# Will this change to a Trainium2 kernel pass its check?

The kernel runs 3 model parts in a row (gemma, jetmoe, whisper) on the 8 cores of one Trainium2 chip. It is written with Tile and Bass and kept as a source tree under src/, which a build step joins into one file. The check builds it, runs it in the instruction-level simulator with the race detector on, and compares the outputs with a reference. The source before the change passes.

## The change

~~~diff
--- a/src/common/plan.py
+++ b/src/common/plan.py
@@ -67,8 +67,8 @@
     "temp": _on("temp", 0, 3584),
     "w_mid": _on("slot5", 0, 18432),
     "w_up": _on("slot7", 0, 18432),
-    "w_down": _on("slot3", 0, 18432),
-    "memT": _on("slot9", 0, 16384),
+    "w_down": _on("slot9", 0, 16384),
+    "memT": _on("slot3", 0, 18432),
     "kv": _on("routed", 0, 16384),
     "land": _on("slot0", 0, 16384),
     "small": _on("slot2", 0, 8192),
@@ -132,6 +132,7 @@
         "self_pT": 6,
         "self_mix": 5,
         "memT": (0, 1),
+        "kv_beside_sums": (4, 1),
         "kv": (2, 3, 4),
         "kv_last": (6, 7),
         "columns": (5, 6),
--- a/src/jetmoe/config.py
+++ b/src/jetmoe/config.py
@@ -43,7 +43,9 @@
     + [(r, 4, 10, 6) for r in range(10, 22, 4)]
 )
 COMPLETE = (7, 9, 12, 12)
-SEND_BEHIND = 2 * N_PIECES + COMPLETE[1]
+FIRST = COMPLETE[1] + 1
+URGENT = 2 * N_PIECES + FIRST
+SEND_BEHIND = URGENT - 1
 def input_shard_spec():
     return {
         "w_gate": (EIGHT, None, None),
--- a/src/jetmoe/down.py
+++ b/src/jetmoe/down.py
@@ -3,7 +3,7 @@
 from src.common.steps import critical, step
 from src.common.types import ACT, BF16, DVE, N_CORES, P, ts
 from src.jetmoe.config import (
-    COMPLETE, CUT_BANKS, DOWN, DOWN_BANKS, GROUPS, LAST, NF, N_BANKS, N_GROUPS, N_PIECES, PER_BANK, SEND_BEHIND, SUMS, TB,
+    COMPLETE, CUT_BANKS, DOWN, DOWN_BANKS, FIRST, GROUPS, LAST, NF, N_BANKS, N_GROUPS, N_PIECES, PER_BANK, SEND_BEHIND, SUMS, TB,
     TURN_BANKS, WIN, in_batch,
 )
 from src.jetmoe.routed import slots_matmul
@@ -68,7 +68,6 @@
     i, at = in_batch(g)
     src, dst = k.bank[TURN_BANKS[g][u]][:].bitcast(BF16)[:, 0:width], k.y_send[i][:, u, at : at + width]
     step(getattr(k.nc, name), [(p.turned[g], u + 1)], lambda: copy(k.nc, (DVE, ACT)[u], dst, src), p.rows[g])
-FIRST = COMPLETE[1] + 1
 SHARED_BEHIND = {n: n - 1 for n in range(1, TB + 1)}
 TURN_BEHIND = COMPLETE[0] + 2
 def piece_slots(k, first, end):
@@ -76,10 +75,12 @@
 def down_section(k, p):
     b = k.bank
     done = {
-        (p.sent, TB): [k.s_send, k.hs_all, k.wsd],
+        (p.summed, 1): piece_slots(k, 0, 2),
+        (p.summed, TB): [k.hs_all, k.wsd],
+        (p.sent, TB): [k.s_send],
         (p.rows[0], 2): [k.y_send[0], b[0], b[1]],
         (p.rows[1], 2): [k.y_send[1], b[2], b[3], b[6], b[7], k.yw, k.const.ident],
-        (p.full[1], 1): [b[4], b[5], k.hid, *piece_slots(k, 0, FIRST)],
+        (p.full[1], 1): [b[4], b[5], k.hid, *piece_slots(k, 2, FIRST)],
     }
     with critical(k, "down", done):
         for n in range(FIRST):
--- a/src/jetmoe/order.py
+++ b/src/jetmoe/order.py
@@ -94,12 +94,12 @@
     place_send(k)
 def rows(k):
     down_section(k, k.p)
-    k.map.free("sg", "hs_all")
+    k.map.free("sg", "hs_all", "slot3", "slot4")
     shared_rows_exchange(k)
     k.arrivals = [send_rows(k, i) for i in range(LAST)]
 def last_rows(k):
     last_rows_section(k, k.p)
-    k.map.free(*(f"slot{i}" for i in range(RING)), "routed")
+    k.map.free(*(f"slot{i}" for i in range(RING) if i not in (3, 4)), "routed")
     k.arrivals.append(send_rows(k, LAST))
 def collect_first(k):
     for i in range(LAST):
--- a/src/schedule.py
+++ b/src/schedule.py
@@ -6,7 +6,7 @@
 from src.gemma.plan import place_output
 from src.gemma.order_mlp import down_tile, end as end_gemma, first_units, last_share, other_units
 from src.jetmoe.combine import store, sum_batch
-from src.jetmoe.config import D as D_JETMOE, EARLY, LAST, OWN, RING, TB, batch_columns
+from src.jetmoe.config import D as D_JETMOE, EARLY, LAST, OWN, RING, TB, URGENT, batch_columns
 from src.jetmoe.loads import load_gates, load_ring, weight_pieces
 from src.jetmoe.order import (
     begin_start, collect_first, end, fall_back, first_part, fourth_part, gate_projection, gather, last_rows, last_sums,
@@ -16,12 +16,12 @@
 from src.jetmoe.plan import add_slots, place_gates, place_last_bank, place_ring
 from src.jetmoe.route import load_slots_in_use
 from src.whisper.config import D as D_WHISPER
-from src.whisper.loads import load_first, load_second
+from src.whisper.loads import load_first, load_keys, load_second
 from src.whisper.order import (
-    background, before_x, first_norm, first_residual, mix, mlp_half as whisper_mlp, queries, scores, second_residual,
+    before_x, first_keys, first_norm, first_residual, mix, mlp_half as whisper_mlp, queries, scores, second_residual,
     self_attention, spread_vectors,
 )
-from src.whisper.plan import open_exchange, place_first, place_late, place_middle, place_small, place_x
+from src.whisper.plan import open_exchange, place_first, place_keys, place_late, place_middle, place_small, place_x
 def early_pieces(j, end, after=None):
     first = len(j.ring.slots)
     add_slots(j, end)
@@ -79,7 +79,7 @@
     j.map.free("keep", "temp")
     place_x(w)
     gate_projection(j, w.x_landing)
-    load_ring(j, RING, None)
+    load_ring(j, RING, URGENT)
     up_projection(j)
 def jetmoe_to_whisper(j, w):
     def hand_on(k, i):
@@ -89,9 +89,13 @@
             to_everyone(k.ex, w.x_landing, slice(cols.start, cols.start + n), k.near[i][0:OWN:TB, 0, 0:n])
     rows(j)
     place_first(w)
+    place_keys(w)
+    load_keys(w)
+    load_ring(j, URGENT, None)
     load_first(w)
     w.warm = Warm(w, j.warm.zeros)
     before_x(w)
+    first_keys(w, [j.bank[b] for b in j.map.banks("turned")[0]])
     for i in range(LAST):
         sum_batch(j, i)
         hand_on(j, i)
@@ -102,7 +106,6 @@
     load_second(w, handed_on)
     open_exchange(w)
     collect_first(j)
-    background(w)
 def whisper(j, w):
     place_small(w)
     first_norm(w, lambda: last_sums(j))
--- a/src/whisper/cross_kv.py
+++ b/src/whisper/cross_kv.py
@@ -1,11 +1,19 @@
 from itertools import count
 from src.common.matmul import accumulate, affine, copy, turn
-from src.common.types import ACT, ALU, BF16, DVE, P, ts
+from src.common.types import ACT, ALU, BF16, DVE, F32, P, ts
 from src.whisper.config import HF, NF, NK
 from src.whisper.prologue import vector_units
+def borrowed(tiles):
+    def place(what, shape, dtype, turn):
+        bank, (p, *dims) = tiles[turn % len(tiles)][:], shape
+        bank = bank if dtype == F32 else bank.bitcast(dtype)
+        if len(dims) == 1:
+            return bank[0:p, 0 : dims[0]]
+        return bank[0:p, 0 : dims[0] * dims[1]].rearrange("p (a c) -> p a c", a=dims[0])
+    return place
 def transpose(k, f, half):
     def unit():
-        pt = k.map.bank("memT", [P, 5, P], BF16, turn=half)
+        pt = k.psum("memT", [P, 5, P], BF16, half)
         k.last = turn(k.nc, k.const.ident, [(pt[:, a, :], k.mem[f][:, 5 * half + a :: NK]) for a in range(5)])
         dst = k.memT[:, 5 * half : 5 * half + 5, ts(f, P)]
         return lambda: copy(k.nc, (DVE, ACT)[half], dst, pt[:])
@@ -60,9 +68,9 @@
 def reads(name, pending):
     return pending[0] == "T" and name[0] != "T" and pending[1] == name[1]
 def kv_units(k):
-    k.kv_banks, turns = "kv", count()
+    turns = count()
     def bank(shape):
-        return k.map.bank(k.kv_banks, shape, turn=next(turns))
+        return k.psum(k.kv_banks, shape, F32, next(turns))
     units = vector_units(k, bank)
     for f in range(NF):
         v = v_frames(k, f, bank)
--- a/src/whisper/loads.py
+++ b/src/whisper/loads.py
@@ -2,16 +2,19 @@
 from src.whisper.config import NK, NM
 def vectors(k):
     first = [(k.rowsA[n : n + 1], s) for n, s in enumerate(("g_a", "b_a"))]
-    first += [(k.b_qkv[:, n], "b_" + s) for n, s in enumerate("qkv")] + [(k.b_ck[:], "b_ck")]
+    first += [(k.b_qkv[:, n], "b_" + s) for n, s in enumerate("qkv")]
     norms = [(k.rowsB[n : n + 1], s) for n, s in enumerate(("g_c", "b_c", "g_m", "b_m"))]
     rest = [(k.rowsO[n : n + 1], s) for n, s in enumerate(("b_o", "b_co", "b_down"))]
     rest += [(k.b_cv[:], "b_cv"), (k.b_cq[:], "b_cq")]
-    groups = (([k.rowsA, k.b_qkv, k.b_ck], first), ([k.rowsB], norms), ([k.rowsO, k.b_cv, k.b_cq], rest))
+    groups = (([k.rowsA, k.b_qkv], first), ([k.rowsB], norms), ([k.rowsO, k.b_cv, k.b_cq], rest))
     return [Load(tiles, [(dst, as_row(k.ins[s])) for dst, s in rows]) for tiles, rows in groups]
 def halves(tiles, src):
     return [whole(tile, src[:, 5 * n : 5 * n + 5]) for n, tile in enumerate(tiles)]
 def mem(k, f):
     return whole(k.mem[f], by_tile(k.ins["mem"])[:, f])
+def load_keys(k):
+    keys = [mem(k, 0), *halves(k.w_ck, by_partition(k.ins["w_ck"])), *(mem(k, f) for f in (1, 2, 3))]
+    k.stream.section("whisper_keys", [whole(k.b_ck, as_row(k.ins["b_ck"])), *keys])
 def load_first(k):
     w_qkv = [whole(w, by_partition(k.ins["w_" + s])) for w, s in zip(k.w_qkv, "qkv")]
     k.stream.section("whisper_first", [*vectors(k), *w_qkv])
@@ -21,12 +24,9 @@
     full = Load([k.w_oO], [(k.w_oO[:, 0::2], wo[0:128]), (k.w_oO[:, 1::2], wo[192:320])])
     middle = Load([k.w_oC], [(k.w_oC[:].rearrange("p q c -> p (q c)"), mid)])
     up_bias = Load([k.b_up], [(k.b_up[:], as_row(k.ins["b_up"]))])
-    keys = [mem(k, 0), *halves(k.w_ck, by_partition(k.ins["w_ck"])), mem(k, 1), mem(k, 2)]
-    k.stream.section("whisper_second", [*keys, full, middle, mem(k, 3), up_bias], after=after, window=[(3, 3)])
-def middle_loads(k):
-    w_cq = whole(k.w_cq, by_partition(k.ins["w_cq"]))
-    groups = [mem(k, 4), w_cq, mem(k, 5)], halves(k.w_cv, by_partition(k.ins["w_cv"]))
-    return [[piece for load in group for piece in load.pieces] for group in groups]
+    loads = [mem(k, 4), full, middle, mem(k, 5), whole(k.w_cq, by_partition(k.ins["w_cq"]))]
+    values = halves(k.w_cv, by_partition(k.ins["w_cv"]))
+    k.stream.section("whisper_second", [*loads, *values, up_bias], after=after, window=[(3, 3)])
 def late_loads(k):
     ins = k.ins
     wco = ins["w_co"][:, :].rearrange("(i r) c -> r i c", r=320)
--- a/src/whisper/order.py
+++ b/src/whisper/order.py
@@ -7,9 +7,9 @@
     cross_mix, cross_norm, cross_out, cross_q, cross_q_tiles, cross_qc_tile, cross_scores, cross_softmax,
     cross_spread, cross_transpose, fold_cq, spread_cq, swap_cq,
 )
-from src.whisper.cross_kv import kv_units, reads, swap_k, swap_v
+from src.whisper.cross_kv import borrowed, kv_units, reads, swap_k, swap_v
 from src.whisper.layer_norm import ln1_normalize, ln1_transpose
-from src.whisper.loads import late_loads, middle_loads
+from src.whisper.loads import late_loads
 from src.whisper.mlp import (
     down, exchange_partials, final_residual, fold_up, gather_output, mlp, reduce_columns, store,
 )
@@ -25,16 +25,20 @@
 def spread_vectors(k):
     feature_columns(k, k.rowsA, k.lnA, k.map.bank("ln_rows", [P, NK, 2]))()
     qkv_bias(k)
-def background(k):
+def first_keys(k, banks):
+    k.kv_banks, k.psum = "kv_beside_sums", borrowed(banks)
     k.bg = Background(k, kv_units(k), reads)
-    k.late = late_loads(k)
-    k.middle = middle_loads(k)
+    k.bg.run("T00 T01 k_bias K00 T10 T11 K01 K10 K11")
+    k.bg.settle()
+    k.psum = k.map.bank
 def first_norm(k, meanwhile):
     ln1_normalize(k)
-    k.bg.run("T00 T01")
-    k.warm(3, 4)
+    k.bg.run("T20 T21")
+    k.bg.settle()
+    k.warm(2, 4)
     ln1_transpose(k)
-    meanwhile()
+    k.bg.run("K20 K21")
+    k.bg.settle()
     out = residual_columns(k)
     project_qkv(k, 0)
     project_qkv(k, 1)
@@ -42,58 +46,58 @@
     evacuate_qk(k)
     swap_c(k)
     project_qkv(k, 2)
+    meanwhile()
+    k.kv_banks = "kv"
 def self_attention(k):
-    run = k.bg.run
+    run, k.bg.loads = k.bg.run, late_loads(k)
     self_transposes(k)
     self_scores(k, 0)
     self_scores(k, 1)
     evacuate_v(k)
-    run("k_bias K00a K01a")
-    k.warm(2, 0)
+    run("T30 T31 M0")
+    k.warm(1, 0)
     self_softmax(k, 0)
     self_softmax(k, 1)
     self_mix_transpose(k, (0, 1))
     k.warm(1, 0)
     self_mix_o(k)
     gather_mix_o(k)
-    run("K00b")
+    run("K30")
     self_transposes_c(k)
-    run("T10")
+    run("T40")
     self_scores(k, 2)
-    run("T11")
+    run("T41")
     self_softmax(k, 2)
-    run("K01b T20")
+    run("K31 T50")
     self_mix_transpose(k, (2,))
     k.warm(1, 4)
     self_mix_c(k)
     gather_mix_c(k)
     row_tables(k)
     clear_middle_head(k)
-    run("K10 K11 T21")
-    k.stream.behind(k.middle[0], k.last)
+    run("T51 M2 K40")
+    k.bg.settle()
+    swap_k(k, 0, 4)
 def first_residual(k):
     run = k.bg.run
-    run("M0 own K20")
+    run("own K41")
     k.res1 = residual(k, "residual", k.xb, 4, 0, "res1")
-    o_projection(k, lambda: run("K21 T30"), lambda: run("T31"))
-    k.stream.behind(k.middle[1], k.sums_sent)
+    o_projection(k, lambda: run("K50"), lambda: run("K51"))
 def queries(k):
     bg = k.bg
-    bg.run("norms K30")
-    bg.run("T40 K31")
+    bg.run("norms M4 v_bias")
+    bg.settle()
+    swap_k(k, 4, 6)
     fold_cq(k)
-    bg.loads += k.late
-    bg.run("T41 M2")
+    bg.run("V00 V01")
     spread_cq(k)
-    bg.run("K40")
-    swap_k(k, 0, 4)
-    bg.run("T50 T51 K41")
+    bg.run("V10")
     cross_q(k)
-    bg.run("K50 K51 M4 v_bias", load=False)
+    bg.run("V11", load=False)
     swap_cq(k)
     cross_q_tiles(k)
     bg.settle()
-    swap_k(k, 4, 6)
+    swap_v(k, 0, 2)
     k.kv_banks = "kv_last"
     k.res2 = residual(k, "residual2", k.x1f, 5, 2, "res2", more=6)
 def value(k, f, load=True):
@@ -101,9 +105,6 @@
     k.bg.settle()
     swap_v(k, f, f + 1)
 def scores(k):
-    k.bg.run("V00 V01 V10 V11")
-    k.bg.settle()
-    swap_v(k, 0, 2)
     cross_scores(k, 0)
     cross_qc_tile(k)
     cross_softmax(k, 0)
--- a/src/whisper/plan.py
+++ b/src/whisper/plan.py
@@ -34,6 +34,9 @@
     k.xn = m.tile("temp", "xn", [T, D])
     k.qk = m.tile("temp", "qk", [T, 2, CW])
     k.v = m.tile("temp", "v", [T, CW])
+def place_keys(k):
+    k.memT = k.map.tile("memT", "memT", [P, NK, HF])
+    k.kn = k.map.tile("memT", "kn", [P, 2 * HF])
 def place_middle(k):
     m = k.map
     k.mem += [m.tile("w_mid", f"mem{f}", [P, D]) for f in (4, 5)]
@@ -45,8 +48,6 @@
     k.b_up = m.tile("w_up", "b_up", [1, UP])
     k.w_down = m.tile("w_down", "w_down", [P, NM, D])
     k.P = [m.tile(region, f"P{j}", [120, 2 * HF]) for j, region in enumerate(("w_up", "w_down"))]
-    k.memT = m.tile("memT", "memT", [P, NK, HF])
-    k.kn = m.tile("kv", "kn", [P, 2 * HF])
     k.vn = m.tile("kv", "vn", [P, NF, 320])
     k.kco = m.tile("kv", "kco", [P, HF])
 def place_small(k):
~~~

## Review

The change moves Whisper key loading into JetMoE's down phase and frees slot3 and slot4 earlier. Which regions does src/common/plan.py place at which offsets?

~~~text
$ cat -n src/common/plan.py | sed -n '1,80p'
1	SBUF_BYTES = 212_832
2	BANK_BYTES = 2048
3	N_BANKS = 8
4	def _stack(base, sizes):
5	    spans = {}
6	    for name, size in sizes.items():
7	        spans[name] = (base, size)
8	        base += size
9	    return spans
10	def _end(spans, name):
11	    return sum(spans[name])
12	_GEMMA = _stack(
13	    0,
14	    {
15	        "hid0": 18432,
16	        "hid1": 18432,
17	        "hid2": 18432,
18	        "hid3": 18432,
19	        "wo": 9216,
20	        "h2": 18432,
21	        "wr": 9216,
22	        "w0": 24576,
23	        "w1": 24576,
24	        "w2": 24576,
25	        "work": 22400,
26	        "keep": 4288,
27	        "gates": 256,
28	    },
29	)
30	_ALL = {"const": (_end(_GEMMA, "gates"), 1568)}
31	_GEMMA["w1_down"] = (_GEMMA["w1"][0], 8064)
32	_GEMMA["rows"] = (_GEMMA["w2"][0], 18432)
33	_GEMMA["mine"] = (_end(_GEMMA, "rows"), 4736)
34	def _slots(*places):
35	    spans = [(_GEMMA[name][0] + offset + 8192 * i, 8192) for name, offset, count in places for i in range(count)]
36	    return {f"slot{i}": span for i, span in enumerate(spans)}
37	_JETMOE = {
38	    **_slots(("w1", 8064, 2), ("wr", 0, 1), ("hid0", 0, 2), ("hid1", 0, 2), ("hid2", 0, 2), ("hid3", 0, 2)),
39	    "shared": (_GEMMA["work"][0], 16896),
40	    "early": (_GEMMA["work"][0] + 16896, 5504),
41	    "gates": _GEMMA["gates"],
42	    "route": (_GEMMA["h2"][0], 4512),
43	    "hidden": (_GEMMA["h2"][0], 3200),
44	    "zeros": (_GEMMA["wr"][0] + 8192, 1024),
45	    "hs_all": (_GEMMA["hid3"][0] + 16384, 11264),
46	    "arrive": (_GEMMA["h2"][0], 8192),
47	    "near": (_GEMMA["h2"][0] + 8192, 10240),
48	    "xT": (_GEMMA["w0"][0], 16384),
49	    "routed": (_GEMMA["w0"][0], 16384),
50	    "rows": (_GEMMA["w0"][0] + 16384, 16256),
51	    "sg": (_GEMMA["rows"][0], 14784),
52	    "temp": (_GEMMA["mine"][0], 3584),
53	    "keep": _GEMMA["keep"],
54	    "send": (_GEMMA["work"][0], 8192),
55	    "dense_a": (_GEMMA["hid3"][0] + 16384, 11264),
56	    "dense_b": (_GEMMA["rows"][0], 11264),
57	    "dense_w": (_GEMMA["h2"][0], 18432),
58	}
59	def _on(name, offset, size):
60	    return (_JETMOE[name][0] + offset, size)
61	_WHISPER = {
62	    "x": (_end(_JETMOE, "temp"), 2560),
63	    "load1": _on("sg", 0, 18432),
64	    "load2": _on("hs_all", 0, 11264),
65	    "load3": _on("shared", 8192, 8704),
66	    "keep": _on("keep", 0, 4288),
67	    "temp": _on("temp", 0, 3584),
68	    "w_mid": _on("slot5", 0, 18432),
69	    "w_up": _on("slot7", 0, 18432),
70	    "w_down": _on("slot3", 0, 18432),
71	    "memT": _on("slot9", 0, 16384),
72	    "kv": _on("routed", 0, 16384),
73	    "land": _on("slot0", 0, 16384),
74	    "small": _on("slot2", 0, 8192),
75	    "residual": _on("early", 0, 5504),
76	    "late1": _on("rows", 0, 12288),
77	    "residual2": _on("rows", 12288, 3968),
78	    "late2": _on("arrive", 0, 8192),
79	}
80	PLAN = {"all": _ALL, "gemma": _GEMMA, "jetmoe": _JETMOE, "whisper": _WHISPER}
~~~

The lines give the regions: slot3 starts at byte 0, slot4 at 8192, slot9 at 55296 and hs_all at 71680, so memT now covers 0 to 18432. The bank groups were not in these lines. Which PSUM banks belong to turned, sums, kv, kv_last, memT and the other groups?

~~~text
$ cat -n src/common/plan.py | sed -n '80,159p'
80	PLAN = {"all": _ALL, "gemma": _GEMMA, "jetmoe": _JETMOE, "whisper": _WHISPER}
81	BANKS = {
82	    "gemma": {
83	        "xT": (0, 1, 6),
84	        "k": 2,
85	        "v": 3,
86	        "q": (4, 5),
87	        "rot": 7,
88	        "scores": 6,
89	        "pT": 1,
90	        "mix": 7,
91	        "g_a2": 0,
92	        "g_m2": 2,
93	        "y": (2, 3),
94	        "row_y": 1,
95	        "row_x": 7,
96	        "row_z": 0,
97	        "sum_y": 0,
98	        "sum_x": 6,
99	        "sum_z": 0,
100	        "x1T": 0,
101	        "r2": 6,
102	        "w_gate": (4, 2),
103	        "w_up": (5, 3),
104	        "w_gate_section": (0, 2, 4),
105	        "w_up_section": (1, 3, 5),
106	        "y2": (6, 7),
107	    },
108	    "jetmoe": {
109	        "route": 5,
110	        "weigh": 4,
111	        "all": tuple(range(N_BANKS)),
112	        "x_turned": (6, 0),
113	        "shared": (0, 0, 6, 0),
114	        "shared_turned": (6, 7),
115	        "shared_rows": (6, 7),
116	        "gathered": (1, 2, 3, 4, 5, 7),
117	        "dense": (1, 2, 3, 6),
118	        "cut": ({"vector": 0, "scalar": 1}, {"vector": 2, "scalar": 3}, {"vector": 4}, {"scalar": 5}),
119	        "turned": ((6, 7), (6, 7), (6, 7), (6, 7)),
120	        "sums": ({"vector": 0, "scalar": 1}, {"vector": 2, "scalar": 3}, {"vector": 2}, {"scalar": 3}),
121	    },
122	    "whisper": {
123	        "ln_rows": 5,
124	        "b_qkv": 4,
125	        "hT": (7, 5),
126	        "x_own": 4,
127	        "qk": 6,
128	        "v": 7,
129	        "qkT": 5,
130	        "qkcT": 7,
131	        "self_scores": (6, 5, 7),
132	        "self_pT": 6,
133	        "self_mix": 5,
134	        "memT": (0, 1),
135	        "kv": (2, 3, 4),
136	        "kv_last": (6, 7),
137	        "columns": (5, 6),
138	        "gram": 7,
139	        "cq_rows": 0,
140	        "cq_gb": 5,
141	        "cq": 7,
142	        "cqT": 7,
143	        "cqcT": 5,
144	        "cross_scores": (0, 3),
145	        "cross_pT": (0, 1, 3, 4),
146	        "norm": 0,
147	        "cross_mix": (2, 5),
148	        "upgb": 4,
149	        "x2T": 7,
150	        "up": (0, 1, 2, 3, 4),
151	        "spread3": 6,
152	        "down": (7, 5, 0),
153	        "reduce": 4,
154	    },
155	}
~~~

The diff splits the ring load that starts at RING in two at URGENT. How are N_PIECES, COMPLETE, FIRST, SEND_BEHIND, the groups and the ring size set in the JetMoE configuration?

~~~text
$ cat -n src/jetmoe/config.py | sed -n '1,60p'
1	from src.common.matmul import Accumulators
2	from src.common.plan import BANKS
3	from src.common.types import EIGHT, N_CORES, P
4	T = 512
5	TB = T // P
6	D = 2048
7	ND = D // P
8	E = 8
9	F = 2816
10	NF = F // P
11	FS = 1408
12	FSL = FS // N_CORES
13	FSA, FSB = P, FSL - P
14	FSJ = FSL // 16
15	DSL = D // N_CORES
16	OWN = T // N_CORES
17	QOWN = OWN // TB
18	EPS = 1e-5
19	CAP = 168
20	WIN = 32
21	STRIDE = 170
22	PER_BANK = 3
23	SUMS = Accumulators(PER_BANK, CAP, STRIDE)
24	N_BANKS = 8
25	UNIT = 2048
26	PIECE = 2 * UNIT
27	N_PIECES = ND * F // PIECE
28	BLOCKS_PER_PIECE = PIECE // P
29	RING = 11
30	EARLY = 5
31	BLOCKS_BEFORE = 11
32	GROUPS = ((0, 6), (6, 4), (10, 3), (13, 3))
33	N_GROUPS = len(GROUPS)
34	DOWN_BANKS = ((0, 3), (3, 3), (6, 2), (8, 2), (10, 3), (13, 3))
35	CUT_BANKS, TURN_BANKS, SUM_BANKS = (BANKS["jetmoe"][name] for name in ("cut", "turned", "sums"))
36	BATCHES = ((0,), (1,), (2, 3))
37	LAST = 2
38	IN_SBUF = (2, 4, 8)
39	DOWN = (
40	    [(r, 2, 0, 16) for r in range(0, 10, 2)]
41	    + [(r, 4, 0, 6) for r in range(10, 22, 4)]
42	    + [(r, 6, 6, 4) for r in range(10, 22, 6)]
43	    + [(r, 4, 10, 6) for r in range(10, 22, 4)]
44	)
45	COMPLETE = (7, 9, 12, 12)
46	SEND_BEHIND = 2 * N_PIECES + COMPLETE[1]
47	def input_shard_spec():
48	    return {
49	        "w_gate": (EIGHT, None, None),
50	        "w_up": (EIGHT, None, None),
51	        "w_down": (EIGHT, None, None),
52	        "w_sg": (None, EIGHT),
53	        "w_su": (None, EIGHT),
54	        "w_sd": (None, EIGHT),
55	    }
56	def batch_columns(i):
57	    first, (last, n) = GROUPS[BATCHES[i][0]][0], GROUPS[BATCHES[i][-1]]
58	    return slice(first * P, (last + n) * P)
59	def batch_width(i):
60	    return batch_columns(i).stop - batch_columns(i).start
~~~

RING is 11, N_PIECES is 16*2816/4096 = 11, COMPLETE[1] is 9, so FIRST is 10, URGENT is 32 and SEND_BEHIND stays 31. The diff rewrites the done table of the down section. What does src/jetmoe/down.py release there, and where do p.summed and p.sent rise in the section's order?

~~~text
$ cat -n src/jetmoe/down.py | sed -n '71,150p'
71	FIRST = COMPLETE[1] + 1
72	SHARED_BEHIND = {n: n - 1 for n in range(1, TB + 1)}
73	TURN_BEHIND = COMPLETE[0] + 2
74	def piece_slots(k, first, end):
75	    return k.ring.holding(2 * N_PIECES + first, 2 * N_PIECES + end)
76	def down_section(k, p):
77	    b = k.bank
78	    done = {
79	        (p.sent, TB): [k.s_send, k.hs_all, k.wsd],
80	        (p.rows[0], 2): [k.y_send[0], b[0], b[1]],
81	        (p.rows[1], 2): [k.y_send[1], b[2], b[3], b[6], b[7], k.yw, k.const.ident],
82	        (p.full[1], 1): [b[4], b[5], k.hid, *piece_slots(k, 0, FIRST)],
83	    }
84	    with critical(k, "down", done):
85	        for n in range(FIRST):
86	            down_pieces(k, p, [n])
87	            if n in SHARED_BEHIND:
88	                see_hidden(k, p, N_BANKS)
89	                shared_down_products(k, p, SHARED_BEHIND[n])
90	            if n == TURN_BEHIND:
91	                turn_windows(k, p, 0)
92	        turn_windows(k, p, 1)
93	        take_shared_rows(k, p)
94	        for name in ("vector", "scalar"):
95	            for g in (0, 1):
96	                cut_windows(k, p, g, name)
97	                copy_rows(k, p, g, name)
98	        k.nc.gpsimd.wait_ge(p.freed, SEND_BEHIND)
99	def last_rows_section(k, p):
100	    b = k.bank
101	    done = {
102	        (p.rows[3], 2): [k.y_send[LAST], k.yw, k.const.ident, b[6], b[7]],
103	        (p.full[3], 1): [k.hid, *piece_slots(k, FIRST, len(DOWN))],
104	        (p.cut[2], 1): [b[4]],
105	        (p.cut[3], 1): [b[5]],
106	    }
107	    with critical(k, "last_rows", done):
108	        down_pieces(k, p, range(FIRST, len(DOWN)))
109	        for g in (2, 3):
110	            turn_windows(k, p, g)
111	        for name in ("vector", "scalar"):
112	            for g in (2, 3):
113	                cut_windows(k, p, g, name)
114	            for g in (2, 3):
115	                copy_rows(k, p, g, name)
~~~

The down section holds pieces of k.ring by number. Where are the ring, its slots, holding, take, and p.summed and p.sent defined and used over the whole of src?

~~~text
$ grep -rnE 'def holding|def take|def add_slots|place_ring|class Ring|p\.summed|p\.sent|summed|\.ring\.|SEND_BEHIND|def load_ring' src
src/jetmoe/down.py:6:    COMPLETE, CUT_BANKS, DOWN, DOWN_BANKS, GROUPS, LAST, NF, N_BANKS, N_GROUPS, N_PIECES, PER_BANK, SEND_BEHIND, SUMS, TB,
src/jetmoe/down.py:31:        piece = k.ring.take(k.nc.tensor, 2 * N_PIECES + n)
src/jetmoe/down.py:58:        nc.tensor.wait_ge(p.sent, TB)
src/jetmoe/down.py:75:    return k.ring.holding(2 * N_PIECES + first, 2 * N_PIECES + end)
src/jetmoe/down.py:79:        (p.sent, TB): [k.s_send, k.hs_all, k.wsd],
src/jetmoe/down.py:98:        k.nc.gpsimd.wait_ge(p.freed, SEND_BEHIND)
src/jetmoe/config.py:46:SEND_BEHIND = 2 * N_PIECES + COMPLETE[1]
src/jetmoe/shared.py:49:        k.nc.tensor.wait_ge(p.sent, b - 1)
src/jetmoe/shared.py:54:        p.signal(mm, *[p.summed] * (j == FSJ - 1))
src/jetmoe/shared.py:55:def take_shared_rows(k, p):
src/jetmoe/shared.py:58:        step(k.nc.scalar, [(p.summed, b + 1)], lambda: k.nc.scalar.copy(rows, place), p.sent)
src/jetmoe/plan.py:31:def place_ring(k):
src/jetmoe/plan.py:33:def add_slots(k, end):
src/jetmoe/plan.py:34:    for n in range(len(k.ring.slots), end):
src/jetmoe/plan.py:35:        k.ring.slots.append(k.map.tile(f"slot{n}", f"slot{n}", [P, PIECE]))
src/jetmoe/routed.py:11:        for name in ("started", "tile3", "blocks", "gated", "upped", "filled", "summed", "sent"):
src/jetmoe/routed.py:15:        self.freed = k.ring.freed
src/jetmoe/routed.py:69:    slots = k.ring.holding(0, N_PIECES)
src/jetmoe/routed.py:81:    slots = k.ring.holding(N_PIECES, 2 * N_PIECES)
src/jetmoe/loads.py:17:def load_ring(k, first, end, window=None, after=None):
src/jetmoe/loads.py:18:    k.stream.section(f"ring{first}", [k.ring.feed(first, k.pieces[first:end], window)], after=after)
src/whisper/mlp.py:56:    nc, (summed, by_dve, by_act) = k.nc, k.sems.steps()
src/whisper/mlp.py:59:        (summed, 3): [k.hid, k.w_down, *dn],
src/whisper/mlp.py:77:            last.then_inc(summed, 1)
src/whisper/mlp.py:80:            step(queue, [(summed, b + 1)], lambda: copy(nc, engine, k.y3[:, lo:hi, :], dn[b][:]), sem)
src/schedule.py:16:from src.jetmoe.plan import add_slots, place_gates, place_last_bank, place_ring
src/schedule.py:26:    first = len(j.ring.slots)
src/schedule.py:40:    place_ring(j)
src/common/ring.py:9:        return self.ring.holding(self.first, self.first + len(self.sources))
src/common/ring.py:24:class Ring:
src/common/ring.py:29:    def holding(self, first, end):
src/common/ring.py:33:    def take(self, engine, i):
src/common/ring.py:51:            self.pieces.append(self.ring.take(self.engine, self.first + len(self.pieces)))
src/common/ring.py:56:        return [] if self.left[i] else [self.ring.freed]
~~~

rows frees sg and hs_all after the down section; in the base one ring section runs from RING to the end, and the slots of its w_down pieces, 22 to 34, are released through down_section and last_rows_section. How does src/common/ring.py map a piece to a slot, and what waits guard a refill?

~~~text
$ cat -n src/common/ring.py | sed -n '1,75p'
1	from dataclasses import dataclass
2	@dataclass
3	class Feed:
4	    ring: "Ring"
5	    first: int
6	    sources: list
7	    window: int = None
8	    def listed(self):
9	        return self.ring.holding(self.first, self.first + len(self.sources))
10	    def load(self, sync):
11	        ring = self.ring
12	        for i, (src, shape) in enumerate(self.sources, self.first):
13	            if i >= ring.count:
14	                sync.wait_ge(ring.freed, i - ring.count + 1)
15	            if self.window and i >= self.window:
16	                ring.take(sync, i - self.window)
17	            size = 1
18	            for extent in shape:
19	                size *= extent
20	            dst = ring.slots[i % ring.count][:, 0:size]
21	            if len(shape) == 2:
22	                dst = dst.rearrange("p (a d) -> p a d", a=shape[0])
23	            sync.dma_start(out=dst, in_=src).then_inc(ring.fed[i % ring.count], 16)
24	class Ring:
25	    def __init__(self, sems, count):
26	        self.count, self.slots = count, []
27	        self.fed = sems.many("fed", count)
28	        self.freed = sems.one("freed")
29	    def holding(self, first, end):
30	        return [self.slots[i % self.count] for i in range(first, min(end, first + self.count))]
31	    def feed(self, first, sources, window=None):
32	        return Feed(self, first, sources, window)
33	    def take(self, engine, i):
34	        engine.wait_ge(self.fed[i % self.count], 16 * (i // self.count + 1))
35	        return self.slots[i % self.count]
36	class Signals:
37	    def __init__(self):
38	        self.owed = []
39	    def __call__(self, instruction, *sems):
40	        queue = [*self.owed, *sems]
41	        if queue:
42	            instruction.then_inc(queue[0], 1)
43	        self.owed = queue[1:]
44	class Blocks:
45	    def __init__(self, ring, engine, first, count, per_piece):
46	        self.ring, self.engine, self.first, self.per_piece = ring, engine, first, per_piece
47	        self.left, self.pieces = [per_piece] * count, []
48	    def at(self, n, width):
49	        i, at = divmod(n, self.per_piece)
50	        while len(self.pieces) <= i:
51	            self.pieces.append(self.ring.take(self.engine, self.first + len(self.pieces)))
52	        return self.pieces[i][:, at * width : (at + 1) * width]
53	    def used(self, n):
54	        i = n // self.per_piece
55	        self.left[i] -= 1
56	        return [] if self.left[i] else [self.ring.freed]
~~~

Ring slots go by piece modulo 11, so pieces 32, 33 and 34 use slots 10, 0 and 1, and pieces 25 and 26 use slots 3 and 4. p.summed is signalled in src/jetmoe/shared.py at line 54 and p.sent at line 58. What exactly do the shared down products read, and which tiles does p.summed at TB guarantee to be done?

~~~text
$ cat -n src/jetmoe/shared.py | sed -n '30,85p'
30	    moves = [(tb[:, 0:P], hs[:, 0:FSA]), (tb[0:FSB, P : 2 * P], hs[:, FSA:FSL])]
31	    def copies():
32	        copy(nc, ACT, k.hsT[:, 0, ts(b, P)], tb[:, 0:P])
33	        return copy(nc, ACT, k.hsT[0:FSB, 1, ts(b, P)], tb[0:FSB, P : 2 * P])
34	    step(nc.tensor, [(sem, 2)] if p else [], lambda: turn(nc, k.const.ident, moves), sem)
35	    step(nc.scalar, [(sem, 3)] if p else [], copies, sem)
36	def shared_gather(k):
37	    nj = P // 16
38	    return [
39	        k.ex.everyone(
40	            k.hs_all[:, js, :], src, tracked=True, repeat="R (j i) f -> S (R i) j f", sizes={"j": js.stop - js.start}
41	        )
42	        for src, js in ((k.hsT[:, 0, :], slice(0, nj)), (k.hsT[0:FSB, 1, :], slice(nj, FSJ)))
43	    ]
44	def shared_down_place(k, b):
45	    banks = k.map.banks("shared_rows")
46	    return k.bank[banks[b % len(banks)]][:, 0:DSL]
47	def shared_down_products(k, p, b):
48	    if b > 1:
49	        k.nc.tensor.wait_ge(p.sent, b - 1)
50	    for j in range(FSJ):
51	        mm = k.nc.tensor.matmul(
52	            shared_down_place(k, b), k.hs_all[:, j, ts(b, P)], k.wsd[:, j, :], start=j == 0, stop=j == FSJ - 1,
53	        )
54	        p.signal(mm, *[p.summed] * (j == FSJ - 1))
55	def take_shared_rows(k, p):
56	    for b in range(TB):
57	        rows, place = k.s_send[:, b, :], shared_down_place(k, b)
58	        step(k.nc.scalar, [(p.summed, b + 1)], lambda: k.nc.scalar.copy(rows, place), p.sent)
59	def shared_rows_exchange(k):
60	    sx = k.sx[0:OWN, :].rearrange("m (r f) -> m r f", r=N_CORES)
61	    k.ex.everyone(sx, k.s_send[:], tracked=True, rearrange="R (S i) b f -> S (i b) R f").wait()
~~~

The diff turns background into first_keys, with borrowed banks. What do the Whisper units for keys and values do, with their banks and dependencies?

~~~text
$ cat -n src/whisper/cross_kv.py | sed -n '1,80p'
1	from itertools import count
2	from src.common.matmul import accumulate, affine, copy, turn
3	from src.common.types import ACT, ALU, BF16, DVE, P, ts
4	from src.whisper.config import HF, NF, NK
5	from src.whisper.prologue import vector_units
6	def transpose(k, f, half):
7	    def unit():
8	        pt = k.map.bank("memT", [P, 5, P], BF16, turn=half)
9	        k.last = turn(k.nc, k.const.ident, [(pt[:, a, :], k.mem[f][:, 5 * half + a :: NK]) for a in range(5)])
10	        dst = k.memT[:, 5 * half : 5 * half + 5, ts(f, P)]
11	        return lambda: copy(k.nc, (DVE, ACT)[half], dst, pt[:])
12	    return unit
13	def k_heads(k, f, n, bank):
14	    cell = {}
15	    dst, bias = k.kn[:, HF * n + 128 * f : HF * n + 128 * f + 128], k.b_ckf[:, n : n + 1]
16	    cols = slice(192 * n, 192 * n + 128)
17	    def multiply(half):
18	        pairs = [(k.w_ck[half][:, a, cols], k.memT[:, 5 * half + a, ts(f, P)]) for a in range(5)]
19	        k.last = accumulate(k.nc, cell["ps"][:], pairs, first=half == 0, last=half == 1)
20	    def first():
21	        cell["ps"] = bank([P, P])
22	        multiply(0)
23	    def second():
24	        multiply(1)
25	        ps = cell["ps"]
26	        if n == 0:
27	            return lambda: k.nc.vector.tensor_scalar(out=dst, in0=ps[:], scalar1=bias, scalar2=None, op0=ALU.add)
28	        return lambda: affine(k.nc, ACT, dst, ps[:], 1.0, bias)
29	    def whole():
30	        first()
31	        return second()
32	    return first, second, whole
33	def k_middle(k, f, bank):
34	    def unit():
35	        ps = bank([P, P])
36	        for a in range(NK):
37	            for b in range(2):
38	                k.nc.tensor.matmul(
39	                    ps[64 * b : 64 * b + 64, :], lhsT=k.w_ck[a // 5][:, a % 5, 128:192],
40	                    rhs=k.memT[:, a, ts(f + b, P)], start=a == 0, stop=a == NK - 1,
41	                )
42	        def out():
43	            for b in range(2):
44	                half = slice(64 * b, 64 * b + 64)
45	                affine(k.nc, ACT, k.kco[0:64, ts(f + b, P)], ps[half, :], 1.0, k.b_ckf[half, 2:3])
46	        return out
47	    return unit
48	def v_frames(k, f, bank):
49	    cell = {}
50	    def pairs(half):
51	        return [(k.memT[:, 5 * half + a, ts(f, P)], k.w_cv[half][:, a, :]) for a in range(5)]
52	    def first():
53	        cell["ps"] = bank([P, 320])
54	        k.last = accumulate(k.nc, cell["ps"][:], pairs(0), last=False)
55	    def second():
56	        ps = cell["ps"]
57	        k.last = accumulate(k.nc, ps[:], pairs(1), first=False)
58	        return lambda: k.nc.vector.tensor_tensor(out=k.vn[:, f, :], in0=ps[:], in1=k.b_cvb[:], op=ALU.add)
59	    return first, second
60	def reads(name, pending):
61	    return pending[0] == "T" and name[0] != "T" and pending[1] == name[1]
62	def kv_units(k):
63	    k.kv_banks, turns = "kv", count()
64	    def bank(shape):
65	        return k.map.bank(k.kv_banks, shape, turn=next(turns))
66	    units = vector_units(k, bank)
67	    for f in range(NF):
68	        v = v_frames(k, f, bank)
69	        for n in range(2):
70	            units[f"T{f}{n}"] = transpose(k, f, n)
71	            for part, unit in zip(("a", "b", ""), k_heads(k, f, n, bank)):
72	                units[f"K{f}{n}{part}"] = unit
73	            units[f"V{f}{n}"] = v[n]
74	        if f % 2 == 0:
75	            units[f"M{f}"] = k_middle(k, f, bank)
76	    return units
77	def swap_k(k, lo, hi):
78	    at = slice(128 * lo, 128 * hi)
79	    def moves(par):
80	        other = (1 - par) * HF
~~~

The caller of the key units is src/whisper/order.py. In which order does the old source run units, warm-ups and residual columns?

~~~text
$ cat -n src/whisper/order.py | sed -n '1,80p'
1	from src.common.order import Background, look_back
2	from src.common.spread import feature_columns
3	from src.common.types import P
4	from src.whisper.columns import co_projection, o_projection, residual
5	from src.whisper.config import NK
6	from src.whisper.cross_attn import (
7	    cross_mix, cross_norm, cross_out, cross_q, cross_q_tiles, cross_qc_tile, cross_scores, cross_softmax,
8	    cross_spread, cross_transpose, fold_cq, spread_cq, swap_cq,
9	)
10	from src.whisper.cross_kv import kv_units, reads, swap_k, swap_v
11	from src.whisper.layer_norm import ln1_normalize, ln1_transpose
12	from src.whisper.loads import late_loads, middle_loads
13	from src.whisper.mlp import (
14	    down, exchange_partials, final_residual, fold_up, gather_output, mlp, reduce_columns, store,
15	)
16	from src.whisper.prologue import clear_middle_head, constants, core_registers, qkv_bias, residual_columns, row_tables
17	from src.whisper.self_attn import (
18	    evacuate_qk, evacuate_v, gather_mix_c, gather_mix_o, project_qkv, self_mix_c, self_mix_o, self_mix_transpose,
19	    self_scores, self_softmax, self_transposes, self_transposes_c, swap_c,
20	)
21	def before_x(k):
22	    k.nc.scalar.preload_act_table_set("natural_log_exp_and_others")
23	    constants(k)
24	    core_registers(k)
25	def spread_vectors(k):
26	    feature_columns(k, k.rowsA, k.lnA, k.map.bank("ln_rows", [P, NK, 2]))()
27	    qkv_bias(k)
28	def background(k):
29	    k.bg = Background(k, kv_units(k), reads)
30	    k.late = late_loads(k)
31	    k.middle = middle_loads(k)
32	def first_norm(k, meanwhile):
33	    ln1_normalize(k)
34	    k.bg.run("T00 T01")
35	    k.warm(3, 4)
36	    ln1_transpose(k)
37	    meanwhile()
38	    out = residual_columns(k)
39	    project_qkv(k, 0)
40	    project_qkv(k, 1)
41	    out()
42	    evacuate_qk(k)
43	    swap_c(k)
44	    project_qkv(k, 2)
45	def self_attention(k):
46	    run = k.bg.run
47	    self_transposes(k)
48	    self_scores(k, 0)
49	    self_scores(k, 1)
50	    evacuate_v(k)
51	    run("k_bias K00a K01a")
52	    k.warm(2, 0)
53	    self_softmax(k, 0)
54	    self_softmax(k, 1)
55	    self_mix_transpose(k, (0, 1))
56	    k.warm(1, 0)
57	    self_mix_o(k)
58	    gather_mix_o(k)
59	    run("K00b")
60	    self_transposes_c(k)
61	    run("T10")
62	    self_scores(k, 2)
63	    run("T11")
64	    self_softmax(k, 2)
65	    run("K01b T20")
66	    self_mix_transpose(k, (2,))
67	    k.warm(1, 4)
68	    self_mix_c(k)
69	    gather_mix_c(k)
70	    row_tables(k)
71	    clear_middle_head(k)
72	    run("K10 K11 T21")
73	    k.stream.behind(k.middle[0], k.last)
74	def first_residual(k):
75	    run = k.bg.run
76	    run("M0 own K20")
77	    k.res1 = residual(k, "residual", k.xb, 4, 0, "res1")
78	    o_projection(k, lambda: run("K21 T30"), lambda: run("T31"))
79	    k.stream.behind(k.middle[1], k.sums_sent)
80	def queries(k):
~~~

The hazards are: borrowed banks 6 and 7 overwritten before a delayed copy; slots 3 and 4 with memT; ring32 against the slots' last readers; early release of hs_all and wsd; kv_beside_sums banks 4 and 1 against live tiles. When does Background emit each unit's copy?

~~~text
$ cat -n src/common/order.py | sed -n '1,70p'
1	from concourse import mybir
2	from src.common.types import P
3	def run(steps, count=None):
4	    while count is None or count > 0:
5	        try:
6	            next(steps)
7	        except StopIteration:
8	            return
9	        if count is not None:
10	            count -= 1
11	def start_after(tc, what, earlier, reason="keep bulk loads out of the exchange's way"):
12	    data = mybir.DependencyInfo(mybir.DependencyClass.Sync, mybir.DependencyReason.DATA)
13	    tc.add_manual_dep(what, earlier.ins.name, data, reason=reason)
14	def ignore(tc, later, earlier, reason):
15	    for one in earlier:
16	        tc.declare_no_dep(later.ins, one.ins, reason=reason)
17	def look_back(nc, tiles):
18	    nc.sync.keepalive_nop([nc.sync.lower_ap(tile[:]) for tile in tiles])
19	WIDTH = 512
20	def make_zeros(k, region):
21	    zeros = k.map.tile(region, "zeros", [P, WIDTH])
22	    k.nc.vector.memset(zeros[:], 0.0)
23	    return zeros
24	class Warm:
25	    def __init__(self, k, zeros, place=None):
26	        self.k, self.zeros = k, zeros
27	        self.place = place or (lambda bank: k.map.bank(bank, [P, WIDTH]))
28	    def __call__(self, count, bank):
29	        out, zeros = self.place(bank), self.zeros
30	        for _ in range(count):
31	            self.k.nc.tensor.matmul(out[:], zeros[:, 0:P], zeros[:], start=True, stop=True)
32	class Background:
33	    def __init__(self, k, units, needs):
34	        self.k, self.units, self.needs = k, units, needs
35	        self.evacuate, self.pending = None, ""
36	        self.loads = []
37	    def run(self, names, load=True):
38	        for name in names.split():
39	            assert not self.pending or not self.needs(name, self.pending), (name, self.pending)
40	            after = self.units.pop(name)()
41	            self.settle()
42	            self.evacuate, self.pending = after, name
43	            if self.loads and load:
44	                self.k.stream.behind([self.loads.pop(0)], self.k.last)
45	    def settle(self):
46	        if self.evacuate:
47	            self.evacuate()
48	        self.evacuate, self.pending = None, ""
~~~

Background emits a unit, then the copy of the unit before it, so on a shared tile a unit that writes the bank of a pending copy would come ahead of that copy; first_keys alternates 6 and 7 if k_bias draws one turn. Which turns and inputs do k_bias, own, norms and v_bias use?

~~~text
$ cat -n src/whisper/prologue.py | sed -n '40,73p'
40	        select(nc, cols, ALU.not_equal, 1.0, -n, 1, -1)
41	    select(nc, k.tokC[:], ALU.not_equal, 1.0, -2 * NB, 1, -1)
42	def qkv_bias(k):
43	    ps = k.map.bank("b_qkv", [T, 3, CW])
44	    spread_row(k, ps[:], k.b_qkv[:])
45	    copy(k.nc, ACT, k.b_qkvb[:], ps[:])
46	def own_columns(k, m):
47	    return bass.ds(k.col0 + m, CW // 2, 2)
48	def residual_columns(k):
49	    pt = k.map.bank("x_own", [80, 2, T], BF16)
50	    turn(k.nc, k.const.ident, [(pt[:, m, :], k.x[:, own_columns(k, m)]) for m in range(2)])
51	    return lambda: copy(k.nc, DVE, k.xb[:], pt[:])
52	def vector_units(k, bank):
53	    nc = k.nc
54	    def k_bias():
55	        ps = bank([P, 3])
56	        for n in range(2):
57	            gather_columns(k, ps[:, n : n + 1], k.b_ck[:, 192 * n : 192 * n + 128])
58	        for lo in (0, 64):
59	            gather_columns(k, ps[lo : lo + 64, 2:3], k.b_ck[:, 128:192])
60	        return lambda: copy(nc, DVE, k.b_ckf[:], ps[:])
61	    def norms():
62	        return feature_columns(k, k.rowsB, k.lnB, bank([P, NK, 4]))
63	    def own():
64	        ps = bank([80, 2, 7])
65	        for m in range(2):
66	            product(nc, ps[:, m, 0:4], k.rowsB[:, own_columns(k, m)], k.const.ident[:4, :4])
67	            gather_columns(k, ps[:, m, 4:7], k.rowsO[:, m::2])
68	        return lambda: copy(nc, DVE, k.own[:], ps[:])
69	    def v_bias():
70	        ps = bank([P, 320])
71	        spread_row(k, ps[:], k.b_cv[:])
72	        return lambda: copy(nc, ACT, k.b_cvb[:], ps[:])
73	    return dict(k_bias=k_bias, norms=norms, own=own, v_bias=v_bias)
~~~

k_bias, own, norms and v_bias draw one turn each. Two facts on the Whisper side are open: does w_down with P1 fit in 16384 bytes, and which banks do the steps draw around the pending units?

~~~text
$ grep -rnE 'map\.banks?\(|^(NM|UP|HF|NF|NK|CW|D|T|FF?|F|M), ?|^(NM|UP|HF|NF|NK|CW|D|T|F|FF) =|kcr' src/whisper
src/whisper/cross_attn.py:11:    rows = k.map.bank("cq_rows", [2, CW])
src/whisper/cross_attn.py:20:    ps = k.map.bank("cq_gb", [T, 2, CW])
src/whisper/cross_attn.py:26:    ps = k.map.bank("cq", [T, CW])
src/whisper/cross_attn.py:33:    pt = k.map.bank("cqT", [P, T], BF16)
src/whisper/cross_attn.py:40:    ptc = k.map.bank("cqcT", [64, TC])
src/whisper/cross_attn.py:44:    s = k.map.bank("cross_scores", [120, 3, 512], turn=j)
src/whisper/cross_attn.py:52:            parts = [(q[:], k.kx[:, at : at + hi - lo]), (k.QC[:], k.kcr[:, at : at + hi - lo])]
src/whisper/cross_attn.py:63:    pp = k.map.bank("cross_pT", [P, 6, 120], BF16, turn=2 * j + g)
src/whisper/cross_attn.py:82:    so = k.map.bank("norm", [P, T + TC])
src/whisper/cross_attn.py:89:        k.oT = k.map.bank("cross_mix", [P, T])
src/whisper/cross_attn.py:90:        k.oC = k.map.bank("cross_mix", [64, TC], turn=1)
src/whisper/cross_kv.py:8:        pt = k.map.bank("memT", [P, 5, P], BF16, turn=half)
src/whisper/cross_kv.py:65:        return k.map.bank(k.kv_banks, shape, turn=next(turns))
src/whisper/cross_kv.py:82:            (1, [(k.kx[:, at], k.kn[:, other + 128 * lo : other + 128 * hi]), (k.kcr[0:64, at], k.kco[0:64, at])])
src/whisper/prologue.py:28:    for t in (k.kco, k.kcr):
src/whisper/prologue.py:43:    ps = k.map.bank("b_qkv", [T, 3, CW])
src/whisper/prologue.py:49:    pt = k.map.bank("x_own", [80, 2, T], BF16)
src/whisper/config.py:2:T = 96
src/whisper/config.py:3:D = 1280
src/whisper/config.py:4:NK = 10
src/whisper/config.py:5:CW = 160
src/whisper/config.py:6:HF = 768
src/whisper/config.py:7:NF = 6
src/whisper/config.py:8:UP = 640
src/whisper/config.py:9:NM = 5
src/whisper/mlp.py:11:        k.upgb_ps = k.map.bank("upgb", [P, NM, 2])
src/whisper/mlp.py:19:    ups = [k.map.bank("up", [P, T], turn=m) for m in range(NM)]
src/whisper/mlp.py:57:    dn = [k.map.bank("down", [P, hi - lo, T], turn=b) for b, (lo, hi) in enumerate(PARTS)]
src/whisper/mlp.py:82:    pt = k.map.bank("x2T", [T, 2, 80])
src/whisper/mlp.py:89:    ps = k.map.bank("reduce", [T, CW])
src/whisper/order.py:26:    feature_columns(k, k.rowsA, k.lnA, k.map.bank("ln_rows", [P, NK, 2]))()
src/whisper/plan.py:89:    k.kcr = m.tile("kv", "kcr", [P, HF])
src/whisper/plan.py:102:    k.landing = [k.qkc_in, k.cqc, k.MO, k.MC, k.X1, k.kx, k.kcr, k.vr, k.vo, k.CO, k.CM, k.X2, k.ST1, k.ST2, k.Y3]
src/whisper/columns.py:24:    yps = [k.map.bank("columns", [80, T], turn=m) for m in range(2)]
src/whisper/self_attn.py:9:        k.qk_ps = k.map.bank("qk", [T, 2, CW])
src/whisper/self_attn.py:10:        k.v_ps = k.map.bank("v", [T, CW])
src/whisper/self_attn.py:20:    ptc = k.map.bank("qkcT", [64, 2, T], BF16)
src/whisper/self_attn.py:28:    k.s_ps.append(k.map.bank("self_scores", [T, T], turn=h))
src/whisper/self_attn.py:44:    mo = k.map.bank("self_mix", [P, 2, T])
src/whisper/self_attn.py:50:    mc = k.map.bank("self_mix", [32, T])
(42 lines in all)
~~~

NM is 5, so w_down with P1 takes 12800+3072 = 15872 of 16384 bytes, and memT with kn takes 15360+3072 = 18432 exactly. Bank, slot and ring hazards were worked through on printed lines without a conflict; what a later section does with a load semaphore stays open. Does the changed kernel pass the check?

## Verdict

1. The change loads Whisper's keys after the down section, computes their first units before last_rows, and frees slot3 and slot4 early.
2. Memory: ring.py line 20 maps pieces 25 and 26 to slots 3 and 4, and 32 to 34 to slots 10, 0 and 1. Full[1] releases slots 2 to 9. memT with kn takes 15360+3072 = 18432 bytes; w_down with P1 takes 12800+3072 = 15872 of 16384. Both fit.
3. Ring: summed 1 comes after pieces 22 and 23 on the tensor queue, and ring.py line 14 still waits for freed 22, 23 and 24. SEND_BEHIND stays 31.
4. hs_all and wsd are operands of shared.py line 52; summed TB follows the last product.
5. Banks: order.py lines 40 to 42 emit a copy one unit late. The units of first_keys alternate 6, 7, and K20 and K21 take 1 and 4, while the table puts the last sums in 2 and 3. K41, K50 and K51 take 3, 4 and 2, clear of columns 5 and 6 and gram 7.
6. Open: the library's rule for load semaphores was not read; combine.py and late_loads were not read either. Likely harmless, so passing weighs most.

Forecast: passes.

## The check

~~~text
tile_stack_gemma_jetmoe_whisper_b.py: 50 modules, 3271 lines
Relative error of output 0 in the simulator: 7.878e-03
Relative error of output 1 in the simulator: 8.921e-03
Relative error of output 2 in the simulator: 1.002e-02
1 passed
~~~

## What the pass rests on

The changed kernel passed with errors of 7.878e-03, 8.921e-03 and 1.002e-02. The open point about load semaphores was not answered by any line. Which lines of src/jetmoe/combine.py use the JetMoE bank tiles that a new tile in first_keys would overlie?

~~~text
$ grep -rnE 'bank|BANKS|def |nc\.tensor|matmul' src/jetmoe/combine.py
3:from src.common.matmul import copy, product, turn_out
5:from src.jetmoe.config import BATCHES, CAP, E, GROUPS, IN_SBUF, OWN, QOWN, SUM_BANKS, TB, WIN, batch_columns, in_batch
6:def owned_mask(k):
9:def owned_products(k):
12:def owned_positions(k):
15:def weigh_rows(k):
28:def weigh_turn(k):
30:def send_rows(k, i):
32:def sum_places(k, g):
33:    width, (_, at) = GROUPS[g][1] * P // len(SUM_BANKS[g]), in_batch(g)
34:    for n, (name, b) in enumerate(SUM_BANKS[g].items()):
35:        yield slice(at + n * width, at + (n + 1) * width), k.bank[b][0:OWN, 0:width], name
36:def start_sums(k, g):
40:        k.nc.tensor.matmul(ob, k.pair[:], sx, start=True, stop=False, skip_group_check=True)
41:def finish_sums(k, g):
45:            k.nc.tensor.matmul(
48:def copy_sums(k, g):
51:def sum_batch(k, i):
58:def collect(k, i):
60:    def place(rank):
66:def store(k, i):
~~~

Which lines of the changed source set k.psum and k.kv_banks?

~~~text
$ grep -rnE 'psum|kv_banks|borrowed' src/whisper
src/whisper/cross_kv.py:6:def borrowed(tiles):
src/whisper/cross_kv.py:16:        pt = k.psum("memT", [P, 5, P], BF16, half)
src/whisper/cross_kv.py:73:        return k.psum(k.kv_banks, shape, F32, next(turns))
src/whisper/order.py:10:from src.whisper.cross_kv import borrowed, kv_units, reads, swap_k, swap_v
src/whisper/order.py:29:    k.kv_banks, k.psum = "kv_beside_sums", borrowed(banks)
src/whisper/order.py:33:    k.psum = k.map.bank
src/whisper/order.py:50:    k.kv_banks = "kv"
src/whisper/order.py:101:    k.kv_banks = "kv_last"
~~~

The lines show that combine.py sums on the tensor engine into k.bank[b] with b from SUM_BANKS, and that order.py line 29 is where borrowed is chosen. The safety rests on first_keys drawing on JetMoE's own tiles for banks 6 and 7. What does the check report when first_keys makes fresh Whisper bank tiles instead?

first_keys stands before sum_batch and last_rows, which still use JetMoE's bank tiles. Borrowing the tiles of banks 6 and 7 lets both models share one tile each. With k.map.bank, T00 asks for a fresh tile over bank 0 and k_bias for one over bank 4. Tile must likely hold each fresh tile until the old one's last use, yet bank 0 is still summed into and bank 4 still multiplied into by later tensor instructions. Those stand behind the waiting ones on the tensor queue, so the scheduler should find a cycle at the build.

~~~diff
--- a/src/whisper/order.py
+++ b/src/whisper/order.py
@@ -26,7 +26,7 @@
     feature_columns(k, k.rowsA, k.lnA, k.map.bank("ln_rows", [P, NK, 2]))()
     qkv_bias(k)
 def first_keys(k, banks):
-    k.kv_banks, k.psum = "kv_beside_sums", borrowed(banks)
+    k.kv_banks, k.psum = "kv_beside_sums", k.map.bank
     k.bg = Background(k, kv_units(k), reads)
     k.bg.run("T00 T01 k_bias K00 T10 T11 K01 K10 K11")
     k.bg.settle()
~~~

A deadlock at the build is likely: Tile's scheduler should report a tile slot wait of a Whisper bank tile, memT over bank 0 or kv_beside_sums over bank 4, and the simulator should never run.

~~~text
tile_stack_gemma_jetmoe_whisper_b.py: 50 modules, 3271 lines
E   concourse.bass_interp.DeadlockException: Deadlock detected!
E   Tile whisper_memT_114_7422 (needed by I-7423, InstMatmult from src/common/matmul.py:28) is waiting for a slot of tag 'offset=0 bytes=2048 bufs=1 align_bytes=32' of pool 'psum' (bufs=1); all of that tag's slots are held by jetmoe_all_113_4132.
E   If the tiles on a line above must be live at the same time, raise bufs= for their tag or give some of them another tag.
E   If tiles on the same bytes must be live at the same time, give one of them other bytes, for example with offset= or a larger ring window.
Core 0 deadlocked waiting for tile slot whisper_memT_114_7422 (space=PSUM, bytes=262144, tag=Some("offset=0 bytes=2048 bufs=1 align_bytes=32_psum_98")) in I-7423
(cores stuck: [0]; every core's waits and its program are in check.log)
1 failed
~~~

## Why

In src/whisper/order.py, first_keys passes JetMoE's tiles of banks 6 and 7 to borrowed, so its transposes, k_bias and key products draw on those tiles. In src/schedule.py it stands ahead of sum_batch, whose batch 0 still has the tensor engine sum into JetMoE's banks 0 and 1. The changed kernel passed. With k.map.bank in place of borrowed, the build ended in a deadlock: whisper_memT_114_7422 waited for the PSUM slot at offset 0, held by jetmoe_all_113_4132. The runs do not isolate k_bias over bank 4, the early release of slot3 and slot4, or the split ring load at URGENT. In these runs, a fresh Whisper tile over bank 0 held where it was requested after sum_batch for batch 0, and failed where it was requested ahead of it.

Read before the verdict: src/common/plan.py:1-80, src/common/plan.py:80-159, src/jetmoe/config.py:1-60, src/jetmoe/down.py:71-150, src/common/ring.py:1-75, src/jetmoe/shared.py:30-85, src/whisper/cross_kv.py:1-80, src/whisper/order.py:1-80, src/common/order.py:1-70, src/whisper/prologue.py:40-73.
